# Will this change to a Trainium2 kernel pass its check?

The kernel runs 3 model parts in a row (opt350, modernb, gemma1b) on the 8 cores of one Trainium2 chip. It is written with Tile and Bass and kept as a source tree under src/, which a build step joins into one file. The check builds it, runs it in the instruction-level simulator with the race detector on, and compares the outputs with a reference. The source before the change passes.

## The change

~~~diff
--- a/src/common/colnorm.py
+++ b/src/common/colnorm.py
@@ -1,4 +1,5 @@
 from concourse import mybir
+from src.common.warm import fill
 ALU = mybir.AluOpType
 Square = mybir.ActivationFunctionType.Square
 def sum_tiles(cx, bank, src, ready):
@@ -15,20 +16,27 @@
     for j in range(tiles):
         last = pe.eng.matmul(cell, lhsT=src[:, j, :], rhs=ones[:, 0:1], start=j == 0, stop=j == tiles - 1)
     return pe.tick(last)
-def spread_power(cx, t, n, cell, wide, count, eps, ready):
+def spread_power(cx, t, n, cell, wide, count, eps, ready, gap=lambda n: None):
     pe, dve, pool = cx.pe, cx.dve, cx.pool
+    gap(2)
     dve.see(*ready)
     pool.see(dve.tick(dve.eng.tensor_scalar(t.ms[0:n, :], cell, 1.0 / count, eps, op0=ALU.mult, op1=ALU.add)))
     dve.see(pool.tick(pool.eng.tensor_tensor(t.rstd[0:n, :], t.ms[0:n, :], cx.mhalf[0:n, 0:1], ALU.pow)))
     mark = dve.tick(dve.eng.tensor_scalar_mul(t.diag[0:n, 0:n], cx.ident32[0:n, 0:n], t.rstd[0:n, 0:1]))
     pe.see(mark)
-    return pe.tick(pe.eng.matmul(wide, lhsT=cx.ones32[0:n, :], rhs=t.diag[0:n, 0:n], start=True, stop=True))
+    mark = pe.tick(pe.eng.matmul(wide, lhsT=cx.ones32[0:n, :], rhs=t.diag[0:n, 0:n], start=True, stop=True))
+    gap(1)
+    return mark
 def norm_tiles(cx, t, out, v, gain, eps, bank, ready):
-    pe, act, dve = cx.pe, cx.act, cx.dve
+    act, dve = cx.act, cx.dve
+    r, spare = cx.ring.take(cx.pe)
+    gap = lambda n: fill(cx, spare, n)
+    gap(1)
     tiles, n = v.shape[1], v.shape[2]
     act.see(*ready)
     rounded = act.tick(act.eng.copy(t.vb[:], v))
     mark = sum_tiles(cx, bank[:, 0:n], t.vb[:], [rounded])
+    gap(2)
     dve.see(rounded)
     dve.do(dve.eng.tensor_copy(t.c[:], v))
     dve.see(mark)
@@ -40,7 +48,7 @@
     dve.tick(dve.eng.tensor_tensor(t.cg[:], t.c[:], gain.unsqueeze(2).to_broadcast([128, tiles, n]), ALU.mult))
     mark = sum_down(cx, bank[0:n, n:n + 1], t.sqb[:], cx.ones, [squared])
     wide = bank[:, 2 * n:3 * n]
-    mark = spread_power(cx, t, n, bank[0:n, n:n + 1], wide, 128 * tiles, eps, [mark])
+    mark = spread_power(cx, t, n, bank[0:n, n:n + 1], wide, 128 * tiles, eps, [mark], gap)
     dve.see(mark)
     return dve.tick(dve.eng.tensor_tensor(out, t.cg[:], wide.unsqueeze(1).to_broadcast([128, tiles, n]), ALU.mult))
 
--- a/src/common/warm.py
+++ b/src/common/warm.py
@@ -1,9 +1,11 @@
-def warm(cx, n):
+def warm(cx, n, duo=None):
     pe = cx.pe
     pe.see(cx.marks["ones"])
-    _, duo = cx.ring.take(pe)
+    duo = duo or cx.ring.take(pe)[1]
+    fill(cx, duo, n)
+    return pe.tick(pe.eng.matmul(duo[:, 0:1], lhsT=cx.ones[:], rhs=cx.ones[:, 0:1], start=True, stop=True))
+def fill(cx, duo, n):
     rhs = cx.ones[:].unsqueeze(1).to_broadcast([128, 4, 128])
-    for i in range(n):
-        last = pe.eng.matmul(duo[:, 0:512], lhsT=cx.ones[:], rhs=rhs, start=True, stop=True)
-    return pe.tick(last)
+    for _ in range(n):
+        cx.pe.eng.matmul(duo[:, 0:512], lhsT=cx.ones[:], rhs=rhs, start=True, stop=True)
 
--- a/src/modernb/layer.py
+++ b/src/modernb/layer.py
@@ -48,6 +48,7 @@
 def attention(cx, m, acc):
     with section(cx, "modernb_attention") as body:
         scores.close_scores(cx, m, m.opened, [m.kv_free[0], m.q_mark])
+        scores.lower(cx, m)
         v = window.values(cx, m, [m.kv_free[1]])
         probs = open_probs(cx, m, [])
         aug = scores.shift(cx, m)
--- a/src/modernb/scores.py
+++ b/src/modernb/scores.py
@@ -35,12 +35,14 @@
     ring.give(taken[0][0], a)
     ring.give(taken[1][0], b)
     return b
-def shift(cx, t):
-    pe, dve, act, ring = cx.pe, cx.dve, cx.act, cx.ring
+def lower(cx, t):
+    dve = cx.dve
     dve.see(dve.last())
     dve.do(dve.eng.tensor_copy(t.shift[:, :, 0], t.neg[:]))
-    low = dve.tick(dve.eng.tensor_tensor(t.shift[:, :, 1], t.neg[:], t.shift[:, :, 0], ALU.subtract))
-    pe.see(low)
+    t.low = dve.tick(dve.eng.tensor_tensor(t.shift[:, :, 1], t.neg[:], t.shift[:, :, 0], ALU.subtract))
+def shift(cx, t):
+    pe, act, ring = cx.pe, cx.act, cx.ring
+    pe.see(t.low)
     r, duo = ring.take(pe)
     bank = as_bf16(duo)[0:12, 0:128]
     act.see(pe.tick(pe.eng.transpose(bank, t.shift[:].rearrange("p j two -> p (j two)"), cx.ident[:])))
--- a/src/opt350/layer.py
+++ b/src/opt350/layer.py
@@ -34,7 +34,7 @@
         marks = out_projection(cx, t, t.w, acc)
     loads()
     with section(cx, "opt350_first_norm"):
-        warm(cx, 6)
+        warm(cx, 6, cx.side.duo)
         s, duo = cx.ring.take(cx.pe)
         t.x1 = first_norm(cx, t, acc, marks, duo)
         cx.ring.give(r, t.scaled[0], t.scaled[1])
@@ -65,7 +65,7 @@
         marks = add_peers(cx, t, acc)
         t.down_free = cx.pe.last()
         body.free([t.down_free], t.wdown)
-        warm(cx, 12)
+        warm(cx, 18)
         second_norm(cx, t, acc, marks)
 def rest(cx, t):
     norm_rest(cx, t)
--- a/src/opt350/project.py
+++ b/src/opt350/project.py
@@ -1,6 +1,7 @@
 from src.common.consts import column
 from src.common.norm import Stats, row_stats, scale_rows
 from src.common.turn import affine_out, turn_rows
+from src.common.warm import warm
 from src.opt350.config import EPS, KT, OWN
 def add_row(cx, t, acc, i, ready):
     pe = cx.pe
@@ -17,6 +18,7 @@
         pe.eng.matmul(acc[0:OWN, cut], lhsT=cx.ident[0:OWN, 0:OWN], rhs=t.xown[:, cut], start=False, stop=False)
 def out_projection(cx, t, w, acc):
     pe = cx.pe
+    warm(cx, 6, cx.side.duo)
     pe.see(w["wo"])
     marks = []
     for n in (0, 1):
~~~

## Review

The change moves warm-up matmuls onto other PSUM banks and adds a ring take in norm_tiles. Where in src are the ring, its take and give, and the side bank defined?

~~~text
$ grep -rnE 'def take|def give|class .*(Ring|Side|Bank|Duo)|Ring\(|side ?=|side\b.*=|PSUM|psum' src
src/opt350/attention.py:12:    cx.side.credit = [cx.marks["vcols"]]
src/opt350/ffn.py:46:            last = pe.eng.matmul(acc[0:OWN, cut], lhsT=t.hidT[:, m, side * OWN:(side + 1) * OWN], rhs=t.wdown[:, m, cut],
src/opt350/scores.py:43:    pe, act, side = cx.pe, cx.act, cx.side
src/opt350/scores.py:48:    side.credit = [t.augmented[i]]
src/schedule.py:24:    cx.side = SimpleNamespace(duo=cx.duos[3], credit=[])
src/common/arena.py:21:        self.duos = [nc.alloc_psum_tensor(f"duo{i}", [128, 1024], F32) for i in range(4)]
src/common/core.py:19:        self.ring = DuoRing(self.duos[:3])
src/common/rings.py:2:class DuoRing:
src/common/rings.py:7:    def take(self, pe):
src/common/rings.py:12:    def give(self, i, *marks):
~~~

The result placed DuoRing in src/common/rings.py, built from duos 0 to 2 in src/common/core.py line 19, and the side bank as duos[3] in src/schedule.py line 24. How does take pick the bank, and what does it wait for?

~~~text
$ cat -n src/common/rings.py | sed -n '1,60p'
1	from src.common.arena import BF
2	class DuoRing:
3	    def __init__(self, duos):
4	        self.duos = duos
5	        self.credit = [()] * len(duos)
6	        self.turn = 0
7	    def take(self, pe):
8	        i = self.turn % len(self.duos)
9	        self.turn += 1
10	        pe.see(*self.credit[i])
11	        return i, self.duos[i]
12	    def give(self, i, *marks):
13	        self.credit[i] = marks
14	def as_bf16(duo):
15	    return duo.bitcast(BF)
~~~

In what order does the schedule run the models?

~~~text
$ cat -n src/schedule.py | sed -n '1,80p'
1	from types import SimpleNamespace
2	from src.common import exchange
3	from src.common.arena import F32
4	from src.common.consts import build_consts32, place_consts
5	from src.common.core import Core
6	from src.common.section import section
7	from src.gemma1b import layer as gemma
8	from src.gemma1b import plan as gemma_plan
9	from src.modernb import layer as modernb
10	from src.modernb import plan as modernb_plan
11	from src.opt350 import layer as opt
12	from src.opt350 import plan as opt_plan
13	from src.opt350.config import PEERS
14	def store(cx, out, own, slots, rows, lo, hi):
15	    nc = cx.nc
16	    nc.sync.dma_start(out=out[lo:hi, :], in_=own[lo:hi, :])
17	    theirs = out[rows:8 * rows, :].rearrange("(r p) f -> p r f", p=rows)[lo:hi]
18	    nc.sync.dma_start(out=theirs, in_=slots[lo:hi], cond=cx.sp.pid == 0)
19	def to_zero_rows(cx, slots, src, lo, hi, long=False):
20	    return exchange.to_zero(cx, [slots[lo:hi, r, :] for r in range(7)], src[lo:hi, :], long=long)
21	def run(tc, ins, outs):
22	    nc = tc.nc
23	    cx = Core(tc, ins, outs)
24	    cx.side = SimpleNamespace(duo=cx.duos[3], credit=[])
25	    cx.stat = cx.mem.place("stat", "const", 7168, [128, 64], F32)
26	    place_consts(cx)
27	    t, m, g = opt_plan.place(cx), modernb_plan.place(cx), gemma_plan.place(cx)
28	    y0_in = cx.mem.place("y0_in", "west", 0, [96, 7, 1024])
29	    y1_in = cx.mem.place("y1_in", "west", 0, [48, 7, 768])
30	    acc = cx.duos[3]
31	    with exchange.alltoall(cx, t.heads[:], t.mixT[:], "R p (S c) -> S p R c"):
32	        with section(cx, "opt350_heads"):
33	            opt.begin(cx, t)
34	            modernb.begin(cx, m)
35	            build_consts32(cx)
36	            opt.heads(cx, t)
37	    with exchange.four(cx, [t.x1P[:, d, :, :].rearrange("p j c -> p (j c)") for d in range(3)]) as peers:
38	        modernb.constants(cx, m, lambda: opt.open_project(cx, t))
39	        opt.project(cx, t, lambda: modernb.weights(cx, m, 1, [t.heads_in]))
40	        for d in PEERS:
41	            peers.send(d, t.x1T[:].rearrange("p j c -> p (j c)"), d == PEERS[-1])
42	    with exchange.four(cx, [x[:] for x in t.part_in]) as peers:
43	        opt.up_own(cx, t)
44	        opt.up_peers(cx, t)
45	        modernb.weights(cx, m, 2, [t.started])
46	        gemma.first_keys(cx, g, t)
47	        for d in PEERS:
48	            opt.down_peer(cx, t, d)
49	            peers.send(d, t.part_out[d - 1][:], d == PEERS[-1])
50	        modernb.slots(cx, m)
51	    flat = lambda x: x[:].rearrange("p a c -> p (a c)")
52	    with exchange.neighbours(cx, [flat(x) for x in m.kv], flat(m.mine)):
53	        opt.down_own(cx, t)
54	        gemma.projections(cx, g, t)
55	        modernb.keys(cx, m, t.y0, t.y0_marks, lambda: opt.rest(cx, t))
56	    with to_zero_rows(cx, y0_in, t.y0, 0, 48):
57	        modernb.queries(cx, m)
58	        gemma.turn_first(cx, g, t)
59	        modernb.windows(cx, m, acc)
60	    modernb.attention(cx, m, acc)
61	    gemma.attention_weights(cx, g, m)
62	    store(cx, outs[0], t.y0, y0_in, 96, 0, 48)
63	    with exchange.alltoall(cx, g.rows[:], m.rows[:], "R (S t) c -> S (R t) c"):
64	        modernb.feed(cx, m, acc)
65	    with to_zero_rows(cx, y1_in, m.y1, 0, 48):
66	        modernb.out(cx, m, acc)
67	        gemma.turn_second(cx, g)
68	    x2 = g.x2[:].rearrange("p j c -> p (j c)")
69	    with exchange.gather(cx, g.x2all[:].rearrange("p r j c -> p r (j c)"), x2, "R p c -> S p R c"):
70	        gemma.attention(cx, g, m)
71	    store(cx, outs[1], m.y1, y1_in, 48, 0, 48)
72	    with exchange.to_zero(cx, [g.parts[:, r, :] for r in range(7)], g.part_out[:]):
73	        gemma.feed(cx, g)
74	    with to_zero_rows(cx, y0_in, t.y0, 48, 96, long=True):
75	        pass
76	    store(cx, outs[0], t.y0, y0_in, 96, 48, 96)
77	    gemma.last(cx, g)
78	    nc.sync.dma_start(out=outs[2][:, :], in_=g.y2[:])
~~~

Take rotates three duos and waits for the credit last given for that duo, and a take with no give leaves the old credit standing; schedule.py line 30 makes acc the same duos[3] as the side bank. Which duo do the opt350 sections hold as acc when warm now runs on the side bank?

~~~text
$ cat -n src/opt350/layer.py | sed -n '1,80p'
1	from src.common.consts import FIRST_VECTORS, LATER_VECTORS, build_consts, load_vectors
2	from src.common.section import section
3	from src.common.warm import warm
4	from src.opt350 import plan
5	from src.opt350.attention import attention
6	from src.opt350.config import OWN
7	from src.opt350.causal import build_masks
8	from src.opt350.ffn import add_peers, down, hidden, own_base
9	from src.opt350.project import first_norm, open_projection, out_projection
10	from src.opt350.second_norm import rest as norm_rest
11	from src.opt350.second_norm import second_norm
12	def begin(cx, t):
13	    cx.read_pids(cx.dve)
14	    t.loaded = cx.stream.run(plan.qkv_loads(cx, t))
15	    t.w = cx.stream.run({**plan.small_loads(cx, t), **plan.out_load(cx, t), **plan.up_loads(cx, t, 0, 1)})
16	    cx.later_vec = load_vectors(cx, cx.sp, LATER_VECTORS)
17	    t.w.update(cx.stream.run({**plan.up_loads(cx, t, 1, 2), **plan.down_loads(cx, t)}))
18	    build_consts(cx)
19	    t.w["xown"] = plan.load_own(cx, t)
20	    t.vec = load_vectors(cx, cx.act, FIRST_VECTORS)
21	    dve = cx.dve
22	    t.masks = build_masks(cx, t)
23	    dve.tick(dve.eng.memset(t.shift[:], 0.0))
24	    t.ones = dve.tick(dve.eng.memset(t.v[:, :, :, 64:65], 1.0))
25	def heads(cx, t):
26	    warm(cx, 10)
27	    attention(cx, t)
28	def open_project(cx, t):
29	    t.open = cx.ring.take(cx.pe)
30	    open_projection(cx, t, t.w, t.open[1])
31	def project(cx, t, loads):
32	    with section(cx, "opt350_project"):
33	        r, acc = t.open
34	        marks = out_projection(cx, t, t.w, acc)
35	    loads()
36	    with section(cx, "opt350_first_norm"):
37	        warm(cx, 6)
38	        s, duo = cx.ring.take(cx.pe)
39	        t.x1 = first_norm(cx, t, acc, marks, duo)
40	        cx.ring.give(r, t.scaled[0], t.scaled[1])
41	        cx.ring.give(s, *t.x1)
42	def up_own(cx, t):
43	    with section(cx, "opt350_up_own", cx.sp):
44	        cx.pe.see(*t.x1)
45	        t.hid_own = hidden(cx, t, t.w, t.x1T[:], 0, 1, [])
46	def up_peers(cx, t):
47	    with section(cx, "opt350_up_peers"):
48	        t.hid_peers = hidden(cx, t, t.w, t.x1P[:].rearrange("p d j c -> p j d c"), 1, 3, [])
49	def down_peer(cx, t, d):
50	    with section(cx, f"opt350_down_{d}"):
51	        r, acc = cx.ring.take(cx.pe)
52	        marks = down(cx, t, t.w, acc, d, t.hid_peers, True)
53	        ends = []
54	        for n, lane in ((0, cx.act), (1, cx.dve)):
55	            cut = slice(n * 512, (n + 1) * 512)
56	            lane.see(marks[n])
57	            copy = lane.eng.copy if n == 0 else lane.eng.tensor_copy
58	            ends.append(lane.tick(copy(t.part_out[d - 1][:, cut], acc[0:OWN, cut])))
59	        cx.ring.give(r, *ends)
60	def down_own(cx, t):
61	    acc = cx.duos[3]
62	    with section(cx, "opt350_down_own") as body:
63	        own_base(cx, t, acc, t.w)
64	        down(cx, t, t.w, acc, 0, t.hid_own, False)
65	        marks = add_peers(cx, t, acc)
66	        t.down_free = cx.pe.last()
67	        body.free([t.down_free], t.wdown)
68	        warm(cx, 12)
69	        second_norm(cx, t, acc, marks)
70	def rest(cx, t):
71	    norm_rest(cx, t)
~~~

Hazard one is a copy from duos[3] that the new warm may overtake; hazard two is the ring turn shifted by norm_tiles and warm. What order do constants, attention and feed set in src/modernb/layer.py?

~~~text
$ cat -n src/modernb/layer.py | sed -n '1,80p'
1	from concourse import mybir
2	from src.common.consts import N_FIRST, N_ROWS, turn_vectors
3	from src.common.section import section
4	from src.common.tables import load_table
5	from src.modernb import bands, mlp, plan, scores, window
6	from src.modernb import qkv as qkv
7	from src.modernb.enter import enter
8	from src.modernb.mix import mix
9	from src.modernb.probs import close_probs, open_probs
10	from src.modernb.project import add_heads, open_sum, second_norm
11	Gelu = mybir.ActivationFunctionType.Gelu_apprx_tanh
12	def begin(cx, m):
13	    m.w.update(cx.stream.run(plan.loads(cx, m, 0)))
14	    m.edge = cx.mem.place("m_edge", "act", 30 * 1024, [128, 512])
15	    m.tables = bands.load_turns(cx, m)
16	    m.built = bands.build(cx, m, m.edge)
17	    cx.dve.tick(cx.dve.eng.memset(m.v[:, :, :, 64:65], 1.0))
18	def constants(cx, m, first):
19	    with section(cx, "modernb_constants", cx.sp):
20	        first()
21	        cx.read_pids(cx.act)
22	        r, duo = cx.ring.take(cx.pe)
23	        cx.ring.give(r, bands.finish(cx, m, m.edge, m.built, m.tables, duo))
24	        cx.marks["vcols"] = turn_vectors(cx, cx.later_vec, cx.side.duo, N_FIRST, N_ROWS)
25	def slots(cx, m):
26	    with section(cx, "modernb_slots"):
27	        bands.clear_slots(cx, m)
28	def weights(cx, m, batch, after):
29	    with section(cx, f"modernb_weights{batch}"):
30	        m.w.update(cx.stream.run(plan.loads(cx, m, batch), after=after))
31	def keys(cx, m, y0, ready, meanwhile):
32	    with section(cx, "modernb_keys"):
33	        r, duo = cx.ring.take(cx.pe)
34	        mark = enter(cx, m, y0, ready, duo)
35	        cx.ring.give(r, mark, m.xT_mark)
36	        meanwhile()
37	        qkv.keys_values(cx, m, m.w, [mark], [])
38	def queries(cx, m):
39	    with section(cx, "modernb_queries", cx.sp):
40	        cx.read_pids(cx.sp)
41	        m.q_mark = qkv.queries(cx, m, m.w)
42	def windows(cx, m, acc):
43	    with section(cx, "modernb_windows", cx.sp):
44	        m.pad = cx.pool.tick(cx.pool.eng.memset(m.pT[:, 1152:1216], 0.0))
45	        m.opened = scores.open_scores(cx, m, [])
46	        open_sum(cx, m, acc, [])
47	        m.kv_free = [window.cut(cx, cx.dve, m, 0, 6), window.cut(cx, cx.act, m, 6, 6)]
48	def attention(cx, m, acc):
49	    with section(cx, "modernb_attention") as body:
50	        scores.close_scores(cx, m, m.opened, [m.kv_free[0], m.q_mark])
51	        v = window.values(cx, m, [m.kv_free[1]])
52	        probs = open_probs(cx, m, [])
53	        aug = scores.shift(cx, m)
54	        p = close_probs(cx, m, probs, aug)
55	        load_table(cx, Gelu)
56	        mixT = mix(cx, m, [*p, *v, m.pad])
57	        m.heads_free = add_heads(cx, m, m.w, acc, [mixT])
58	        m.h2_mark = second_norm(cx, m, acc, m.heads_free)
59	        body.free([m.heads_free], m.wo)
60	def feed(cx, m, acc):
61	    with section(cx, "modernb_mlp") as body:
62	        hid = mlp.gate_up(cx, m, m.w, [m.h2_mark])
63	        m.up_free = cx.pe.last()
64	        body.free([m.up_free], m.wgate, m.wup)
65	        mlp.down(cx, m, m.w, acc, hid)
66	def out(cx, m, acc):
67	    with section(cx, "modernb_out"):
68	        mlp.turn_out(cx, m, [mlp.keep(cx, m, acc)])
~~~

Hazard two needs the sequence of takes. Which lines of src/modernb take or give a duo?

~~~text
$ grep -rnE 'ring\.(take|give)' src/modernb
src/modernb/mix.py:8:    r, duo = ring.take(pe)
src/modernb/mix.py:29:    ring.give(r, mark)
src/modernb/layer.py:22:        r, duo = cx.ring.take(cx.pe)
src/modernb/layer.py:23:        cx.ring.give(r, bands.finish(cx, m, m.edge, m.built, m.tables, duo))
src/modernb/layer.py:33:        r, duo = cx.ring.take(cx.pe)
src/modernb/layer.py:35:        cx.ring.give(r, mark, m.xT_mark)
src/modernb/probs.py:9:    taken = [ring.take(pe), ring.take(pe)]
src/modernb/probs.py:37:        ring.give(r, mark)
src/modernb/window.py:14:    r, duo = ring.take(pe)
src/modernb/window.py:24:    ring.give(r, *out)
src/modernb/mlp.py:12:        r, duo = ring.take(pe)
src/modernb/mlp.py:29:        ring.give(r, g, mark)
src/modernb/mlp.py:46:    r, duo = cx.ring.take(pe)
src/modernb/mlp.py:55:    cx.ring.give(r, *marks)
src/modernb/mlp.py:61:    r, duo = ring.take(pe)
src/modernb/mlp.py:68:    ring.give(r, mark)
src/modernb/scores.py:9:    taken = [ring.take(pe), ring.take(pe)]
src/modernb/scores.py:35:    ring.give(taken[0][0], a)
src/modernb/scores.py:36:    ring.give(taken[1][0], b)
src/modernb/scores.py:44:    r, duo = ring.take(pe)
src/modernb/scores.py:48:    ring.give(r, mark)
src/modernb/qkv.py:28:    r, duo = ring.take(pe)
src/modernb/qkv.py:30:    s, duo2 = ring.take(pe)
src/modernb/qkv.py:35:    ring.give(r, read)
src/modernb/qkv.py:36:    ring.give(s, copied)
src/modernb/qkv.py:40:    r, duo = ring.take(pe)
src/modernb/qkv.py:43:    ring.give(r, read)
~~~

In src/modernb/layer.py line 24 turn_vectors writes side.duo just before the new warm calls of opt350 may overwrite its columns 0 to 511. That line stores its mark in cx.marks["vcols"] without updating side.credit, and first() opens the projection before it. Which columns of duos[3] does turn_vectors in src/common/consts.py write, and which engine copies them out?

~~~text
$ cat -n src/common/consts.py | sed -n '1,72p'
1	from concourse import mybir
2	from src.common.arena import BF, F32
3	ALU = mybir.AluOpType
4	OUT = -1.0e30
5	def place_consts(cx):
6	    m = cx.mem
7	    cx.ident = m.place("ident", "const", 0, [128, 128])
8	    cx.ones = m.place("ones", "const", 256, [128, 128])
9	    cx.ident32 = m.place("ident32", "const", 512, [128, 128], F32)
10	    cx.ones32 = m.place("ones32", "const", 1024, [128, 128], F32)
11	    cx.odd = m.place("odd", "const", 1536, [96, 48])
12	    cx.vrows = m.place("vrows", "const", 1664, [128, 128])
13	    cx.vcols = m.place("vcols", "const", 1920, [128, 128], F32)
14	    cx.spare = m.place("spare", "const", 7424, [1, 16], F32)
15	    cx.mhalf = m.place("mhalf", "const", 9760, [128, 48], F32)
16	    return [cx.ident, cx.ones, cx.ident32, cx.ones32, cx.odd, cx.vrows, cx.mhalf]
17	def diagonal(cx, t, rows, cols, step=1, first=0):
18	    pool = cx.pool
19	    pool.do(pool.eng.memset(t[:], 0.0))
20	    return pool.tick(pool.eng.affine_select(
21	        t[0:rows, 0:cols], t[0:rows, 0:cols], pattern=[[-step, cols]], compare_op=ALU.not_equal,
22	        fill=1.0, base=-first, channel_multiplier=1))
23	def build_consts(cx):
24	    pool = cx.pool
25	    cx.marks["ident"] = diagonal(cx, cx.ident, 128, 128)
26	    cx.marks["ones"] = pool.tick(pool.eng.memset(cx.ones[:], 1.0))
27	    pool.tick(pool.eng.memset(cx.mhalf[:], -0.5))
28	    cx.marks["odd"] = diagonal(cx, cx.odd, 96, 48, step=2, first=1)
29	def build_consts32(cx):
30	    pool = cx.pool
31	    cx.marks["ident32"] = diagonal(cx, cx.ident32, 128, 128)
32	    cx.marks["ones32"] = pool.tick(pool.eng.memset(cx.ones32[:], 1.0))
33	def numbered(*sizes):
34	    out, first = [], 0
35	    for name, n in sizes:
36	        out.append((name, first, n))
37	        first += n
38	    return out
39	VECTORS = numbered(
40	    ("opt350_b_q", 1), ("opt350_b_k", 1), ("opt350_b_v", 1), ("opt350_g_a", 8), ("opt350_b_a", 8), ("opt350_b_up", 8),
41	    ("modernb_g_a", 6), ("modernb_g_m", 6),
42	    ("gemma1b_g_a", 9), ("gemma1b_g_a2", 9), ("gemma1b_g_m", 9), ("gemma1b_g_m2", 9),
43	    ("gemma1b_g_qn", 2), ("gemma1b_g_kn", 2), ("gemma1b_cos", 1), ("gemma1b_sin", 1),
44	)
45	FIRST_VECTORS, LATER_VECTORS = VECTORS[:6], VECTORS[6:]
46	N_FIRST, N_ROWS = LATER_VECTORS[0][1], VECTORS[-1][1] + VECTORS[-1][2]
47	ROW = {name: (first, n) for name, first, n in VECTORS}
48	def column(cx, name, i=0):
49	    first, n = ROW[name]
50	    assert i < n
51	    return cx.vcols[:, first + i:first + i + 1]
52	def columns(cx, name):
53	    first, n = ROW[name]
54	    return cx.vcols[:, first:first + n]
55	def load_vectors(cx, lane, vectors):
56	    sem = cx.vec_sem[lane is cx.act]
57	    for name, first, n in vectors:
58	        src = cx.ins[name]
59	        flat = src[:, :].flatten() if len(src.shape) == 2 else src[:]
60	        lane.eng.dma_start(out=cx.vrows[first:first + n, :], in_=flat.rearrange("(r f) -> r f", f=128)).then_inc(sem, 16)
61	    return (sem, 16 * len(vectors))
62	def turn_vectors(cx, loaded, duo, first, end):
63	    pe, dve = cx.pe, cx.dve
64	    pe.see(loaded, cx.marks["ident"])
65	    bank = duo[:, 0:64].bitcast(BF)[:, 0:end]
66	    full = pe.tick(pe.eng.transpose(bank, cx.vrows[0:end, :], cx.ident[0:end, 0:end]))
67	    dve.see(full)
68	    return dve.tick(dve.eng.tensor_copy(cx.vcols[:, first:end], bank[:, first:end]))
~~~

Section bodies and barriers may order engines between modernb.constants and opt.project. Does section in src/common/section.py issue a barrier or wait at entry or exit?

~~~text
$ cat -n src/common/section.py | sed -n '1,60p'
1	from contextlib import contextmanager
2	def names_in(instructions):
3	    aps = [getattr(a, "bass_ap", None) for i in instructions for a in (*i.ins, *i.outs)]
4	    return {ap.tensor.name for ap in aps if ap is not None}
5	class Open:
6	    def __init__(self, cx, closer):
7	        self.cx, self.closer, self.done, self.count = cx, closer, {}, 0
8	    def close(self, tensors):
9	        self.closer.eng.wait_ge(*self.closer.last()).then_inc(self.cx.fin, 1)
10	        self.count += 1
11	        self.done[(self.cx.fin, self.count)] = [t[:] for t in tensors]
12	    def free(self, marks, *tensors):
13	        self.closer.see(*marks)
14	        self.close(tensors)
15	@contextmanager
16	def section(cx, name, closer=None):
17	    nc, closer = cx.nc, closer or cx.pool
18	    cx.in_order()
19	    before = {i.name for i in nc.all_instructions()}
20	    state = Open(cx, closer)
21	    with cx.tc.tile_critical(name=name, done=state.done):
22	        yield state
23	        for lane in cx.lanes:
24	            if lane is not closer and lane.n:
25	                closer.see(lane.last())
26	        seen = names_in(i for i in nc.all_instructions() if i.name not in before)
27	        early = {ap.tensor.name for aps in state.done.values() for ap in aps}
28	        state.close([t for t in cx.mem.tensors() if t.name in seen - early])
29	    cx.in_order()
~~~

Section closes on its closer, SP for the constants section, and declares as done those tensors of cx.mem.tensors() that its instructions name, while turn_vectors writes within columns 0 to 63 of duos[3] and the vector engine copies from there after full. Does src/common/arena.py count duos[3] among those tensors?

~~~text
$ cat -n src/common/arena.py | sed -n '1,70p'
1	from concourse import mybir
2	BF = mybir.dt.bfloat16
3	F32 = mybir.dt.float32
4	SIZE = {BF: 2, F32: 4}
5	K = 1024
6	BASE = 16896
7	SPANS = {
8	    "const": (BASE, 10 * K),
9	    "east": (BASE + 10 * K, 30 * K),
10	    "mid": (BASE + 40 * K, 16 * K),
11	    "eastmid": (BASE + 10 * K, 46 * K),
12	    "up": (BASE + 56 * K, 32 * K),
13	    "down": (BASE + 88 * K, 32 * K),
14	    "west": (BASE + 120 * K, 51 * K),
15	    "act": (BASE + 171 * K, 36 * K),
16	}
17	class Arena:
18	    def __init__(self, nc):
19	        self.nc = nc
20	        self.placed = {}
21	        self.duos = [nc.alloc_psum_tensor(f"duo{i}", [128, 1024], F32) for i in range(4)]
22	    def place(self, name, span, at, shape, dtype=BF):
23	        first, room = SPANS[span]
24	        size = SIZE[dtype]
25	        for n in shape[1:]:
26	            size *= n
27	        assert at % 32 == 0 and at + size <= room, (name, at, size, room)
28	        t = self.nc.alloc_sbuf_tensor_at(name, list(shape), dtype, offset=first + at)
29	        self.placed[name] = t
30	        return t
31	    def tensors(self):
32	        return [*self.placed.values(), *self.duos]
~~~

arena.tensors() does include every duo, so the constants section declares duos[3] as done by cx.fin. Section hands done to tc.tile_critical, whose handling of tensors is not yet known. Which docs pages say what done= does at a section's entry and exit?

~~~text
$ grep -rnE 'done=|`done`|tile_critical.*(wait|order|enter|entry)|critical section.*wait' docs
(library or docs, not printed)
~~~

The grep pointed to docs/trainium-docs/programming-models/02-tile.md lines 118 to 160 for done= and entry behaviour. Does a later section whose accesses touch a done tensor wait for that semaphore, or does the kernel have to order duos[3] across two sections by itself?

~~~text
$ cat -n docs/trainium-docs/programming-models/02-tile.md | sed -n '116,172p'
(library or docs, not printed)
~~~

Lines 151 to 153 and 141 to 144 of the page showed that, with done=, later code depending on a section's use of a listed tile waits for the value listed for it, so warm on duos[3] waits for the constants section's fin; hazard one closes there. Hazard two now: the spare duo of norm_tiles is the one after the mix duo, counting the takes: two opened, one values, two probs, one shift, one mix, so it is the second duo of src/modernb/probs.py. Does its give at line 37 carry the mark of its last reader?

~~~text
$ cat -n src/modernb/probs.py | sed -n '1,45p'
1	from concourse import mybir
2	from src.modernb.config import HALF, KT, OWN, SCALE
3	Exp = mybir.ActivationFunctionType.Exp
4	N = KT * OWN
5	def column(a, k, j):
6	    return ((2 * a + k) * KT + j) * OWN
7	def open_probs(cx, t, ready):
8	    pe, ring = cx.pe, cx.ring
9	    taken = [ring.take(pe), ring.take(pe)]
10	    for _, duo in taken:
11	        for k in (0, 1):
12	            rhs = t.maskT[:, k, :].unsqueeze(1).to_broadcast([HALF, KT, OWN])
13	            pe.eng.matmul(duo[0:HALF, k * 512:k * 512 + N], lhsT=cx.ident[0:HALF, 0:HALF], rhs=rhs, start=True, stop=False)
14	    pe.see(*ready)
15	    for k in (0, 1):
16	        for j in range(KT):
17	            for a, (_, duo) in enumerate(taken):
18	                s = slice(64 * a, 64 * a + 64)
19	                at = k * 512 + j * OWN
20	                pe.eng.matmul(duo[0:HALF, at:at + OWN], lhsT=t.win[s, j, k * HALF:(k + 1) * HALF], rhs=t.qT[s, j, :],
21	                              start=False, stop=False)
22	    return taken
23	def close_probs(cx, t, taken, augmented):
24	    pe, act, ring = cx.pe, cx.act, cx.ring
25	    pe.see(augmented)
26	    out = []
27	    for a, (r, duo) in enumerate(taken):
28	        for k in (0, 1):
29	            for j in range(KT):
30	                at = k * 512 + j * OWN
31	                last = pe.eng.matmul(duo[0:HALF, at:at + OWN], lhsT=t.sel[:, j, :], rhs=t.aug[:, 64 * a:64 * a + OWN],
32	                                     start=False, stop=j == KT - 1)
33	        act.see(pe.tick(last))
34	        view = duo[0:HALF, :].rearrange("p (b c) -> p b c", b=2)[:, :, 0:N]
35	        to = t.pT[:, 2 * a * N:2 * (a + 1) * N].rearrange("p (b c) -> p b c", b=2)
36	        mark = act.tick(act.eng.activation(to, view, Exp, scale=SCALE))
37	        ring.give(r, mark)
38	        out.append(mark)
39	    return out
~~~

src/modernb/probs.py line 36 reads each duo on the scalar engine and line 37 gives that mark, so the credit of the spare duo covers its last reader. Does the changed kernel pass the check with these lines as the grounds?

## Verdict

1. The change moves one opt350 warm-up to duos[3], adds another there in out_projection, adds untracked fills in norm_tiles on a ring duo taken without a give, and moves the modernb t.shift writes ahead of values.
2. Weightiest risk: turn_vectors (consts.py 65-68) writes into duos[3], the vector engine copies from it, and modernb/layer.py 24 leaves side.credit alone. The new warm has no kernel wait for that copy. The constants section closes after dve.last (section.py 24-28) and lists the duos that its instructions name, duos[3] among them (section.py 26-28, arena.py 32); by 02-tile.md 153 the new warm's matmul in the project section, which depends on that use, waits for the value. Closed, so no race.
3. Accumulations in duos[3]: the projection uses t.open from the ring (opt350/layer.py 29), own_base comes later (opt350/layer.py 61-63), and open_sum later still (schedule.py 59). Closed.
4. Ring: two opened, one values, two probs, one shift and one mix put the spare on the second probs duo, whose credit is its Exp (probs.py 36-37). In first_norm, s moves off the accumulator. Holds that span other sections in gemma1b were not all opened; weighed as a small risk.
5. t.shift: lower still waits for dve.last, and the transpose waits for t.low.
6. The last fill is untracked; the next tensor-engine tick likely covers it by order. The truth test of the duo in warm stays open, likely harmless. The outcome is likely a pass.

Forecast: passes.

## The check

~~~text
tile_stack_opt350_modernb_gemma1b.py: 50 modules, 2070 lines
Relative error of output 0 in the simulator: 3.932e-03
Relative error of output 1 in the simulator: 6.187e-03
Relative error of output 2 in the simulator: 8.881e-03
1 passed
~~~

## What the pass rests on

The check passed, with relative errors from 3.9e-03 to 8.9e-03, but it did not show which order carries the change. The grounds read so far point to the constants section's fin for duos[3], which section.py lines 24 to 28 raise after the vector engine's last mark. If duos[3] is declared finished before that mark, does the race detector report the warm matmul against the copy of turn_vectors?

The close of the constants section guards the copy of duos[3] into vcols: its fin value comes after the vector engine's last mark, and Tile makes the first warm matmul of the project section wait for it. With duos[3] listed by body.free under an earlier fin value that waits for no vector mark, the tensor engine may overwrite columns 0 to 511 while the vector engine still reads the transposed vectors within columns 0 to 63. Nothing else that was read orders the two, so the race detector should report it.

~~~diff
--- a/src/modernb/layer.py
+++ b/src/modernb/layer.py
@@ -16,12 +16,13 @@
     m.built = bands.build(cx, m, m.edge)
     cx.dve.tick(cx.dve.eng.memset(m.v[:, :, :, 64:65], 1.0))
 def constants(cx, m, first):
-    with section(cx, "modernb_constants", cx.sp):
+    with section(cx, "modernb_constants", cx.sp) as body:
         first()
         cx.read_pids(cx.act)
         r, duo = cx.ring.take(cx.pe)
         cx.ring.give(r, bands.finish(cx, m, m.edge, m.built, m.tables, duo))
         cx.marks["vcols"] = turn_vectors(cx, cx.later_vec, cx.side.duo, N_FIRST, N_ROWS)
+        body.free([], cx.side.duo)
 def slots(cx, m):
     with section(cx, "modernb_slots"):
         bands.clear_slots(cx, m)
~~~

The run should report a PSUM bank conflict: PsumBankConflict on duo3, between the vector engine's copy in turn_vectors (consts.py line 68) and a tensor engine matmul of fill in warm.py, called from out_projection.

~~~text
tile_stack_opt350_modernb_gemma1b.py: 50 modules, 2071 lines
E   concourse.bass_interp.WorkerRaceCondition: Worker process crashed during simulation: 1 (exit code 1), 2 (exit code 1), 3 (exit code 1), 4 (exit code 1), 5 (exit code 1), 6 (exit code 1), 7 (exit code 1), 8 (exit code 1)
E   Worker 1 raised bass_rust.PsumBankConflict: PSUM bank conflict (core 0): DVE READ(duo3) and the earlier PE WRITE(duo3) both use PSUM bank 6, partitions 0-31, and nothing orders them: the earlier instruction is PE instruction #344 and engine DVE is only synchronized with PE instructions through #341. Two engines may not access one 2048-byte PSUM bank within the same 32-partition quadrant at the same time, reads included and whether or not their bytes overlap (here partitions 0-127 on PE and 0-127 on DVE): the bank is one single-ported RAM per partition and the hardware does not arbitrate. On trn2 the NEFF runs to completion and NRT reports TRAINIUM_NC_ERROR_TYPE_PSUM_COLLISION (NRT_EXEC_COMPLETED_WITH_ERR, code 1004), a colliding read can return corrupted data and a colliding Activation or DVE write is mostly dropped; measured for every pairing of a PE write, an Activation read or write and a DVE read or write in one block, clean across quadrants and across banks. Order the two with a semaphore wait, or put them on different banks. (neuron-cc's scheduler fences such pairs, in a pa
E   Prior Instruction I-966 :  PE Matmult out=[dt.float32@duo3_set:[[1024, 128], [1, 512]]] in=[dt.bfloat16@timed_kernel/ones_96_set:[[128, 128], [0, 4], [1, 128]], dt.bfloat16@timed_kernel/ones_96_set:[[128, 128], [1, 128]]] start_tensor_calc=True stop_tensor_calc=True tile_size=(128, 128) tile_position=(0, 0)  layer=timed_kernel
E   Current Instruction I-951 : DVE TensorCopy wait:S[pe]>=49 out=[dt.float32@timed_kernel/vcols_101_set+27:[[128, 128], [1, 54]]] in=[dt.bfloat16@duo3_set+27:[[2048, 128], [1, 54]]]  update:S[dve]++1 layer=timed_kernel
E   Prior WRITE AP: PhysicalAccessPattern(ap=[[1024, 128], [1, 512]], offset=0, dtype=dt.float32, dynamic_ap_info=None, memref='duo3', memsetref='duo3_set', shape_register=None, bass_ap=None)
E   Current READ AP: PhysicalAccessPattern(ap=[[2048, 128], [1, 54]], offset=27, dtype=dt.bfloat16, dynamic_ap_info=None, memref='duo3', memsetref='duo3_set', shape_register=None, bass_ap=None)
E   Prior Instruction Traceback:
E     File "test_sim_stack_opt350_modernb_gemma1b.py", line 1161, in test_tile_stack_opt350_modernb_gemma1b
E       _rtest()
E     File "test_sim_stack_opt350_modernb_gemma1b.py", line 867, in test_tile_stack_opt350_modernb_gemma1b
E       _ret = tile_stack_opt350_modernb_gemma1b_kernel(tc, ins, outs)
E     File "src/main.py:8, in tile_stack_opt350_modernb_gemma1b_kernel
E       schedule__run(tc, ins, outs)
E     File "src/schedule.py:39, in schedule__run
E       opt350_layer__project(cx, t, lambda: modernb_layer__weights(cx, m, 1, [t.heads_in]))
E     File "src/opt350/layer.py:34, in opt350_layer__project
E       marks = opt350_project__out_projection(cx, t, t.w, acc)
E     File "src/opt350/project.py:21, in opt350_project__out_projection
E       common_warm__warm(cx, 6, cx.side.duo)
E     File "src/common/warm.py:5, in common_warm__warm
E       common_warm__fill(cx, duo, n)
E     File "src/common/warm.py:10, in common_warm__fill
E       cx.pe.eng.matmul(duo[:, 0:512], lhsT=cx.ones[:], rhs=rhs, start=True, stop=True)
E   Current Instruction Traceback:
E     File "test_sim_stack_opt350_modernb_gemma1b.py", line 1161, in test_tile_stack_opt350_modernb_gemma1b
E       _rtest()
E     File "test_sim_stack_opt350_modernb_gemma1b.py", line 867, in test_tile_stack_opt350_modernb_gemma1b
E       _ret = tile_stack_opt350_modernb_gemma1b_kernel(tc, ins, outs)
E     File "src/main.py:8, in tile_stack_opt350_modernb_gemma1b_kernel
E       schedule__run(tc, ins, outs)
E     File "src/schedule.py:38, in schedule__run
E       modernb_layer__constants(cx, m, lambda: opt350_layer__open_project(cx, t))
E     File "src/modernb/layer.py:24, in modernb_layer__constants
E       cx.marks["vcols"] = common_consts__turn_vectors(cx, cx.later_vec, cx.side.duo, common_consts__N_FIRST, common_consts__N_ROWS)
E     File "src/common/consts.py:68, in common_consts__turn_vectors
E       return dve.tick(dve.eng.tensor_copy(cx.vcols[:, first:end], bank[:, first:end]))
E   (The other workers' errors are in this exception's `raised`, and on stderr.)
1 failed
~~~

## Why

In `modernb_constants`, `turn_vectors` transposes into duo3 and the vector engine copies the result into `vcols`. The new `warm` in `out_projection` writes columns 0 to 511 of duo3; its code waits for `ones`, not for that copy. The section's closing `fin` value follows the vector engine's last mark and lists duo3 (section.py, lines 23 to 28); per 02-tile.md, with `done=`, later code depending on a body's use of a listed tile waits for its value. With duo3 under an earlier `fin` value, no vector mark awaited, the run failed on this matmul and copy with PsumBankConflict. The runs do not isolate the `norm_tiles` ring take or the moved `t.shift` writes.

With duo3 under the closing value, the source before the change and the changed kernel passed; under the earlier value, the changed kernel failed.

Read before the verdict: src/common/rings.py:1-60, src/schedule.py:1-80, src/opt350/layer.py:1-80, src/modernb/layer.py:1-80, src/common/consts.py:1-72, src/common/section.py:1-60, src/common/arena.py:1-70, docs/trainium-docs/programming-models/02-tile.md:116-172, src/modernb/probs.py:1-45.
